# Will this change to a Trainium2 kernel pass its check?

The kernel runs 3 model parts in a row (bertl, olmo1, exaone) on the 8 cores of one Trainium2 chip. It is written with Tile and Bass and kept as a source tree under src/, which a build step joins into one file. The check builds it, runs it in the instruction-level simulator with the race detector on, and compares the outputs with a reference. The source before the change passes.

## The change

~~~diff
--- a/src/bertl/attend.py
+++ b/src/bertl/attend.py
@@ -15,17 +15,18 @@
     return ins
 def run(k):
     nc, t, bank = k.nc, k.t, k.bank
-    soft = Softmax(k, lambda u: 384, [bank[1:3], bank[3:5]], [bank[7], bank[0]], t["b_p"], t["b_sm"], t["b_inv"])
+    soft = Softmax(k, lambda u: 384, [bank[1:3], bank[3:5]], [bank[0], bank[7]], t["b_p"], t["b_sm"], t["b_inv"])
     made, mixed = k.pe[2:4]
     out_ve, out_ac = k.ve[3], k.ac[1]
-    ve = {n: i + 1 for i, n in enumerate(("q0", "v0", "x3", "x5", "q1", "v1"))}
+    ve = {n: i + 1 for i, n in enumerate(("q0", "x3", "x5", "v0", "q1", "v1"))}
     ac = {n: i + 1 for i, n in enumerate(("k0", "x4", "k1", "r0", "r1"))}
-    at = {n: i + 1 for i, n in enumerate(("q0", "k0", "v0", "x3", "x4", "x5", "q1", "k1", "v1"))}
+    at = {n: i + 1 for i, n in enumerate(("q0", "k0", "x3", "x4", "x5", "v0", "q1", "k1", "v1"))}
     po, ro = (bank[5], bank[1]), (bank[6], bank[2])
     def score(u):
         b, i = divmod(u, 3)
         soft.room(u)
-        fill(k, soft.sbank[u % 2][0], 2)
+        if u > 3:
+            fill(k, soft.sbank[u % 2][0], 1)
         for h in range(2):
             e = slice(h * 64, h * 64 + 64)
             ins = nc.tensor.matmul(soft.sbank[u % 2][h][:, 0:384], t[f"b_qt{b}"][e, i * P : (i + 1) * P], t[f"b_kt{b}"][e, :], start=True, stop=True)
@@ -43,39 +44,41 @@
     with k.section("b_attend") as ends:
         made.up(project(k, "q", 0, bank[5]))
         made.up(project(k, "k", 0, bank[6]))
-        made.up(values(k, 0, bank[7]))
+        made.up(flip(k, 3, bank[0][:].bitcast(BF)))
         nc.tensor.wait_ge(out_ve.sem, ve["q0"])
         nc.tensor.wait_ge(out_ac.sem, ac["k0"])
         score(0)
         score(1)
-        made.up(flip(k, 3, bank[0][:].bitcast(BF)))
         made.up(flip(k, 4, bank[5][:].bitcast(BF)))
         made.up(flip(k, 5, bank[6][:].bitcast(BF)))
-        nc.tensor.wait_ge(out_ve.sem, ve["v0"])
+        made.up(values(k, 0, bank[7]))
+        nc.tensor.wait_ge(out_ve.sem, ve["x3"])
         soft.turn(0)
         score(2)
         nc.tensor.wait_ge(out_ve.sem, ve["x5"])
         nc.tensor.wait_ge(out_ac.sem, ac["x4"])
-        made.up(project(k, "q", 1, bank[0]))
+        made.up(project(k, "q", 1, bank[6]))
+        nc.tensor.wait_ge(out_ve.sem, ve["v0"])
+        soft.turn(1)
         made.up(project(k, "k", 1, bank[5]))
+        soft.turn(2)
         nc.tensor.wait_ge(out_ve.sem, ve["q1"])
-        soft.turn(1)
         nc.tensor.wait_ge(out_ac.sem, ac["k1"])
         score(3)
+        score(4)
         made.up(values(k, 1, bank[6]))
-        for u in range(2, N):
-            soft.turn(u)
-            if u + 2 < N:
-                score(u + 2)
-            if u == 3:
-                nc.tensor.wait_ge(out_ve.sem, ve["v1"])
-                nc.tensor.wait_ge(soft.recip.sem, 3)
-                mix(0)
+        soft.turn(3)
+        score(5)
+        nc.tensor.wait_ge(out_ve.sem, ve["v1"])
+        nc.tensor.wait_ge(soft.recip.sem, 3)
+        mix(0)
+        soft.turn(4)
+        soft.turn(5)
         nc.tensor.wait_ge(soft.recip.sem, N)
         mix(1)
         def queries(b):
             nc.vector.wait_ge(made.sem, at[f"q{b}"])
-            out_ve.up(nc.vector.tensor_scalar(t[f"b_qt{b}"][:], bank[0 if b else 5][:, 0:384], t["b_bq"][:], 0.125, ALU.add, ALU.mult))
+            out_ve.up(nc.vector.tensor_scalar(t[f"b_qt{b}"][:], bank[6 if b else 5][:, 0:384], t["b_bq"][:], 0.125, ALU.add, ALU.mult))
         def keep_values(b):
             nc.vector.wait_ge(made.sem, at[f"v{b}"])
             out_ve.up(nc.vector.tensor_tensor(t[f"b_v{b}"][:], bank[6 if b else 7][:, 0:384].rearrange("p (i c) -> p i c", i=3), t["b_bv"][:].unsqueeze(1).to_broadcast([P, 3, P]), ALU.add))
@@ -93,26 +96,30 @@
                 src, by = (x[:, lo:hi].rearrange("p (s c) -> p s c", s=s1 - s0) for x in (po[b], t[f"b_r{b}"]))
                 k.ve[4].up(nc.vector.tensor_tensor(t["b_mix"][:, s0:s1, c0:c1], src, by, ALU.mult))
         queries(0)
+        keep_x(nc.vector, nc.vector.tensor_copy, out_ve, 3, bank[0])
         soft.best(0)
+        soft.best(1)
+        keep_x(nc.vector, nc.vector.tensor_copy, out_ve, 5, bank[6])
+        soft.inverse(0)
         keep_values(0)
-        keep_x(nc.vector, nc.vector.tensor_copy, out_ve, 3, bank[0])
-        soft.best(1)
-        soft.inverse(0)
-        keep_x(nc.vector, nc.vector.tensor_copy, out_ve, 5, bank[6])
         copy(0)
         soft.best(2)
         soft.inverse(1)
         queries(1)
         copy(1)
-        for u in range(3, N):
-            soft.best(u)
-            soft.inverse(u - 1)
-            copy(u - 1)
-            if u == 3:
-                keep_values(1)
+        soft.inverse(2)
+        copy(2)
+        soft.best(3)
+        soft.best(4)
+        keep_values(1)
+        soft.inverse(3)
+        copy(3)
+        soft.best(5)
+        soft.inverse(4)
+        copy(4)
         send_mix(0)
-        soft.inverse(N - 1)
-        copy(N - 1)
+        soft.inverse(5)
+        copy(5)
         send_mix(1)
         def keys(b):
             nc.scalar.wait_ge(made.sem, at[f"k{b}"])
@@ -121,10 +128,9 @@
             nc.scalar.wait_ge(mixed.sem, b + 1)
             out_ac.up(nc.scalar.copy(t[f"b_r{b}"][:], ro[b][:, 0:384]))
         keys(0)
-        soft.expo(0)
         keep_x(nc.scalar, nc.scalar.copy, out_ac, 4, bank[5])
-        soft.expo(1)
-        soft.expo(2)
+        for u in range(3):
+            soft.expo(u)
         keys(1)
         for u in range(3, N):
             soft.expo(u)
--- a/src/bertl/loads.py
+++ b/src/bertl/loads.py
@@ -11,10 +11,10 @@
         k.nc.gpsimd.dma_start(out=t[f"b_b{n}"][:], in_=k.ins[f"bertl_b_{n}"][:].unsqueeze(1))
     k.nc.gpsimd.dma_start(out=t["b_bv"][:], in_=k.ins["bertl_b_v"][:].partition_broadcast(P))
     k.nc.gpsimd.dma_start(out=t["b_bup"][:], in_=k.ins["bertl_b_up"][:].rearrange("(p j) -> p j", p=P))
-def second(k):
+def second(k, gate):
     t, pid = k.t, k.nc.sync.partition_id()
     wo = k.ins["bertl_w_o"][:, :].rearrange("(r p) c -> p r c", p=P)
-    k.stream.feed("b_wo", [(t[f"b_wo{i}"], [(t[f"b_wo{i}"][:], wo[:, 2 * i : 2 * i + 2, :])]) for i in range(4)])
+    k.stream.feed("b_wo", [(t[f"b_wo{i}"], [(t[f"b_wo{i}"][:], wo[:, 2 * i : 2 * i + 2, :])]) for i in range(4)], gate=gate)
     for lo, hi, first in ((0, 64, 256), (64, 96, 0)):
         k.nc.sync.dma_start(out=t["b_xo"][lo:hi, :], in_=k.ins["bertl_x"][bass.ds(pid * (hi - lo) + first, hi - lo), :])
     k.stream.feed("b_wup", [(t["b_wup"], [(t["b_wup"][:], k.ins["bertl_w_up"][:, :].rearrange("(k p) c -> p k c", p=P))])])
--- a/src/common/exchange.py
+++ b/src/common/exchange.py
@@ -1,10 +1,8 @@
 from contextlib import contextmanager
-from concourse import mybir
-from concourse.replica_groups import get_cc_xor_peer_info
 from src.common.base import GROUP
 @contextmanager
-def meeting(k, recvs, stream=None, extra=0):
-    with k.tc.collective(replica_groups=GROUP, shared_outs=[r[:] for r in recvs], sems=len(recvs) + extra, stream=stream) as cc:
+def meeting(k, recvs, stream=None):
+    with k.tc.collective(replica_groups=GROUP, shared_outs=[r[:] for r in recvs], sems=len(recvs), stream=stream) as cc:
         yield cc
 def scatter(cc, i, recv, send):
     n = cc.remote_dma_broadcast_einops(recv, send, remote_sem=cc.sems[i], rearrange="R p S f -> S p R f")
@@ -15,15 +13,4 @@
 def gather_dram(cc, i, recv, send):
     n = cc.remote_dma_broadcast_einops(recv, send, remote_sem=cc.sems[i], repeat="R p f -> S R p f")
     cc.wait_inc(cc.sems[i], n, acquire=[recv])
-def who(k, cc, base, send):
-    for arm in k.tc.SwitchCoreId([mybir.EngineType.Pool], n=128):
-        rank = arm.logical % 8
-        if rank:
-            peer = get_cc_xor_peer_info(arm.logical, rank)
-            cc.remote_sem_update(cc.sems[base + rank], pid=peer.peer_pid, routing_id=peer.peer_routing_id, dma_engine_mask=peer.peer_dma_mask, release_for_reading=[send])
-        else:
-            cc.wait_entry_barrier(synchronizes=[])
-            for r in range(1, 8):
-                n = get_cc_xor_peer_info(arm.logical ^ r, r).peer_dma_mask.bit_count()
-                cc.wait_inc(cc.sems[base + r], n, acquire_for_writing=[send])
 
--- a/src/exaone/close.py
+++ b/src/exaone/close.py
@@ -3,7 +3,7 @@
 def run(k):
     nc, t = k.nc, k.t
     pe, ve = k.pe[3], k.ve[3]
-    pair = [k.bank[4], k.bank[5]]
+    pair = [k.bank[5], k.bank[1]]
     with k.section("e_close") as ends:
         for c in range(16):
             ins = nc.tensor.transpose(pair[c // 8][:].bitcast(BF)[0:16, c % 8 * P : (c % 8 + 1) * P], t["e_x1h"][:, c * 16 : (c + 1) * 16], t["ident"][:])
--- a/src/olmo1/close.py
+++ b/src/olmo1/close.py
@@ -5,7 +5,7 @@
 def run(k, name, half):
     nc, t = k.nc, k.t
     pe, ve = k.pe[3], k.ve[3]
-    bank, src = k.bank[7 if name == "A" else 6], t[f"o_yg{half}"][:].rearrange("p r (b c) -> p r b c", c=32)
+    bank, src = k.bank[7 if name == "A" else 4], t[f"o_yg{half}"][:].rearrange("p r (b c) -> p r b c", c=32)
     part = slice(64 * half, 64 * half + 64)
     with k.section(f"o_close{name}{half}") as ends:
         for b in range(4):
--- a/src/olmo1/ffn.py
+++ b/src/olmo1/ffn.py
@@ -6,14 +6,26 @@
         at = b * P + q * 32
         ins = k.nc.tensor.matmul(bank[:, 0:256], k.t[f"o_w{n}{kt // 2}"][:, kt % 2, j * P : (j + 1) * P], k.t[f"o_hg{name}"][:, :, at : at + 32], start=kt == 0, stop=kt == 15)
     return ins
+def several(k, name, n, blocks, banks, made):
+    first = None
+    for kt in range(16):
+        q, b = divmod(kt, 4)
+        at = b * P + q * 32
+        for j, bank in zip(blocks, banks):
+            ins = k.nc.tensor.matmul(bank[:, 0:256], k.t[f"o_w{n}{kt // 2}"][:, kt % 2, j * P : (j + 1) * P], k.t[f"o_hg{name}"][:, :, at : at + 32], start=kt == 0, stop=kt == 15)
+            first = first or ins
+            if kt == 15:
+                made.up(ins)
+    return first
 def gates_first(k, name):
     nc, t = k.nc, k.t
     made, acted, done = k.pe[0], k.ac[0], k.ve[0]
     with k.section(f"o_gates{name}") as ends:
+        k.pe[1].up(several(k, name, "g", range(4), k.bank[0:4], made))
         for j in range(8):
             if j >= 4:
                 nc.tensor.wait_ge(acted.sem, j - 3)
-            made.up(project(k, name, "g", j, k.bank[j % 4]))
+                made.up(project(k, name, "g", j, k.bank[j % 4]))
             nc.scalar.wait_ge(made.sem, j + 1)
             acted.up(nc.scalar.activation(t["o_sgA"][:, j, :], k.bank[j % 4][:, 0:256], ACT.Silu))
         end(ends, made, *(t[f"o_wg{i}"] for i in range(8)))
--- a/src/olmo1/plan.py
+++ b/src/olmo1/plan.py
@@ -1,7 +1,7 @@
 from src.common.arena import KB
 from src.common.base import BF, F32, P
 def table():
-    raw = (("q", 19, "start", "b_out"), ("k", 139, "b_up", "b_close"), ("v", 131, "b_close", "e_keys"))
+    raw = (("q", 111, "b_up", "b_close"), ("k", 139, "b_up", "b_close"), ("v", 131, "b_close", "e_keys"))
     rows = [(f"o_raw{n}", at * KB, (P, 16, 256), BF, first, last) for n, at, first, last in raw]
     rows += [("o_wf", 163 * KB, (P, 8, 768), BF, "b_out", "o_qkv"), ("o_fold", 127 * KB, (P, 4, 256), F32, "b_out", "e_keys")]
     rows += [(f"o_cs{i}", (179 + i) * KB, (P, 4, P), BF, "start", "b_flip") for i in range(2)]
--- a/src/schedule.py
+++ b/src/schedule.py
@@ -3,7 +3,7 @@
 from src.bertl.config import GROUPS
 from src.common import consts
 from src.common.base import BF
-from src.common.exchange import gather, meeting, scatter, who
+from src.common.exchange import gather, meeting, scatter
 from src.common.first import Stores, to_first
 from src.common.warm import bridge
 from src.exaone import attend as e_attend, close as e_close, ffn as e_ffn, keys as e_keys, loads as e_loads, out as e_out
@@ -26,29 +26,24 @@
     consts.make(k.nc, t)
     b_loads.vectors(k)
     o_loads.first(k)
-    b_loads.second(k)
-    o_loads.projections(k, "q")
+    b_loads.second(k, gate=(k.pe[2], 2))
     bridge(k, 7, 14)
     b_flip.run(k)
     b_attend.run(k)
     o_tables.run(k)
     bridge(k, 7, 10)
-    with meeting(k, [t["b_got"]], extra=8) as m:
-        who(k, m, 1, t["b_mix"][:])
+    with meeting(k, [t["b_got"]]) as m:
         scatter(m, 0, t["b_got"][:], t["b_mix"][:])
     b_out.spread(k, ("g_a", "b_a"))
-    o_fold.run(k, "q")
     b_out.project(k)
-    with meeting(k, [t["b_xgA"], t["b_xgB"]], extra=8) as m:
+    with meeting(k, [t["b_xgA"], t["b_xgB"]]) as m:
         for i, (n, g) in enumerate(GROUPS):
             b_out.norm(k, n, g)
-            if n == "A":
-                who(k, m, 2, t["b_x1tA"][:])
             gather(m, i, t[f"b_xg{n}"][:], t[f"b_x1t{n}"][:])
     b_out.spread(k, ("g_m", "b_m"))
     bridge(k, 7, 16)
-    e_loads.past(k, "k", gate=(k.pe[0], 1))
-    o_loads.projections(k, "k")
+    o_loads.projections(k, "qk", gate=(k.pe[0], 1))
+    e_loads.past(k, "k")
     b_ffn.up(k, "A")
     with meeting(k, [t["b_ygA"], t["b_ygB"]]) as m:
         for i, n in enumerate("AB"):
@@ -56,13 +51,12 @@
                 b_ffn.up(k, n)
             b_ffn.down(k, n)
             scatter(m, i, t[f"b_yg{n}"][:], t[f"b_yp{n}"][:])
-    o_fold.run(k, "k")
+            o_fold.run(k, "qk"[i])
     o_loads.projections(k, "v", gate=(k.pe[1], 1))
     o_loads.output(k, 0, 3)
     b_close.run(k, "A")
-    with meeting(k, [t["o_ng"]], extra=8) as m:
+    with meeting(k, [t["o_ng"]]) as m:
         o_enter.run(k)
-        who(k, m, 1, t["o_nt"][:])
         gather(m, 0, t["o_ng"][:], t["o_nt"][:])
     b_close.run(k, "B")
     o_enter.residual(k)
@@ -72,7 +66,7 @@
 def olmo1(k):
     t = k.t
     o_loads.output(k, 3, 16, gate=(k.pe[0], 1))
-    o_loads.hidden(k, "g", 0, 3)
+    o_loads.hidden(k, "g", 0, 4)
     o_qkv.run(k)
     y0 = {n: k.nc.dram_tensor(f"y0{n}", [8, 128, g.width], BF) for n, g in GROUPS}
     with meeting(k, list(y0.values()), "first0") as m:
@@ -80,21 +74,18 @@
             to_first(k, m, i, y0[n][:, :, :], lambda r: [(y0[n][r, :, :], t[f"b_y0{n}"][:])])
     o_loads.gain(k)
     o_attend.run(k)
-    with meeting(k, [t["o_got"]], extra=8) as m:
-        who(k, m, 1, t["o_mix"][:])
+    with meeting(k, [t["o_got"]]) as m:
         scatter(m, 0, t["o_got"][:].rearrange("p r h c -> p r (h c)"), t["o_mix"][:].rearrange("p s h c -> p s (h c)"))
     o_out.spread(k)
     bridge(k, 7, 12)
-    o_loads.hidden(k, "g", 3, 8, gate=(k.pe[1], 1))
     o_out.project(k)
-    with meeting(k, [t["o_hgA"], t["o_hgB"]], extra=8) as m:
+    with meeting(k, [t["o_hgA"], t["o_hgB"]]) as m:
         for i, n in enumerate("AB"):
             o_out.norm(k, n)
-            if n == "A":
-                who(k, m, 2, t["o_htA"][:])
             gather(m, i, t[f"o_hg{n}"][:], t[f"o_ht{n}"][:])
     bridge(k, 6, 14)
-    o_loads.hidden(k, "u", 0, 8, gate=(k.pe[0], 1))
+    o_loads.hidden(k, "g", 4, 8, gate=(k.pe[1], 1))
+    o_loads.hidden(k, "u", 0, 8)
     o_loads.down(k)
     e_loads.attention(k)
     e_loads.past(k, "v")
~~~

## Review

The diff reorders b_attend, swaps the banks handed to Softmax, and moves score, turn and copy on the engines. This read of src/bertl/attend.py asks which bank each old matmul and flip uses and what each one waits for, so that the new order can be set against it.

~~~text
$ cat -n src/bertl/attend.py | sed -n '1,80p'
1	from src.bertl.flip import flip, target
2	from src.common.base import ACT, ALU, BF, P
3	from src.common.order import end
4	from src.common.softmax import Softmax
5	from src.common.warm import fill
6	N = 6
7	def project(k, w, b, bank):
8	    for kt in range(8):
9	        ins = k.nc.tensor.matmul(bank[:, 0:384], k.t[f"b_w{w}"][:, kt, :], k.t[f"b_xt{b}"][:, kt, :], start=kt == 0, stop=kt == 7)
10	    return ins
11	def values(k, b, bank):
12	    for i in range(3):
13	        for kt in range(8):
14	            ins = k.nc.tensor.matmul(bank[:, i * P : (i + 1) * P], k.t[f"b_xt{b}"][:, kt, i * P : (i + 1) * P], k.t["b_wv"][:, kt, :], start=kt == 0, stop=kt == 7)
15	    return ins
16	def run(k):
17	    nc, t, bank = k.nc, k.t, k.bank
18	    soft = Softmax(k, lambda u: 384, [bank[1:3], bank[3:5]], [bank[7], bank[0]], t["b_p"], t["b_sm"], t["b_inv"])
19	    made, mixed = k.pe[2:4]
20	    out_ve, out_ac = k.ve[3], k.ac[1]
21	    ve = {n: i + 1 for i, n in enumerate(("q0", "v0", "x3", "x5", "q1", "v1"))}
22	    ac = {n: i + 1 for i, n in enumerate(("k0", "x4", "k1", "r0", "r1"))}
23	    at = {n: i + 1 for i, n in enumerate(("q0", "k0", "v0", "x3", "x4", "x5", "q1", "k1", "v1"))}
24	    po, ro = (bank[5], bank[1]), (bank[6], bank[2])
25	    def score(u):
26	        b, i = divmod(u, 3)
27	        soft.room(u)
28	        fill(k, soft.sbank[u % 2][0], 2)
29	        for h in range(2):
30	            e = slice(h * 64, h * 64 + 64)
31	            ins = nc.tensor.matmul(soft.sbank[u % 2][h][:, 0:384], t[f"b_qt{b}"][e, i * P : (i + 1) * P], t[f"b_kt{b}"][e, :], start=True, stop=True)
32	        soft.scored.up(ins)
33	    def mix(b):
34	        nc.tensor.wait_ge(soft.copied.sem, 3 * b + 3)
35	        for h in range(2):
36	            e = slice(h * 64, h * 64 + 64)
37	            for j in range(3):
38	                nc.tensor.matmul(po[b][e, 0:384], t[f"b_v{b}"][:, j, e], t[f"b_pT{b}"][:, h, j, :], start=j == 0, stop=j == 2)
39	        for i in range(3):
40	            for h in range(2):
41	                ins = soft.spread(ro[b][h * 64 : h * 64 + 64, i * P : (i + 1) * P], 3 * b + i, h)
42	        mixed.up(ins)
43	    with k.section("b_attend") as ends:
44	        made.up(project(k, "q", 0, bank[5]))
45	        made.up(project(k, "k", 0, bank[6]))
46	        made.up(values(k, 0, bank[7]))
47	        nc.tensor.wait_ge(out_ve.sem, ve["q0"])
48	        nc.tensor.wait_ge(out_ac.sem, ac["k0"])
49	        score(0)
50	        score(1)
51	        made.up(flip(k, 3, bank[0][:].bitcast(BF)))
52	        made.up(flip(k, 4, bank[5][:].bitcast(BF)))
53	        made.up(flip(k, 5, bank[6][:].bitcast(BF)))
54	        nc.tensor.wait_ge(out_ve.sem, ve["v0"])
55	        soft.turn(0)
56	        score(2)
57	        nc.tensor.wait_ge(out_ve.sem, ve["x5"])
58	        nc.tensor.wait_ge(out_ac.sem, ac["x4"])
59	        made.up(project(k, "q", 1, bank[0]))
60	        made.up(project(k, "k", 1, bank[5]))
61	        nc.tensor.wait_ge(out_ve.sem, ve["q1"])
62	        soft.turn(1)
63	        nc.tensor.wait_ge(out_ac.sem, ac["k1"])
64	        score(3)
65	        made.up(values(k, 1, bank[6]))
66	        for u in range(2, N):
67	            soft.turn(u)
68	            if u + 2 < N:
69	                score(u + 2)
70	            if u == 3:
71	                nc.tensor.wait_ge(out_ve.sem, ve["v1"])
72	                nc.tensor.wait_ge(soft.recip.sem, 3)
73	                mix(0)
74	        nc.tensor.wait_ge(soft.recip.sem, N)
75	        mix(1)
76	        def queries(b):
77	            nc.vector.wait_ge(made.sem, at[f"q{b}"])
78	            out_ve.up(nc.vector.tensor_scalar(t[f"b_qt{b}"][:], bank[0 if b else 5][:, 0:384], t["b_bq"][:], 0.125, ALU.add, ALU.mult))
79	        def keep_values(b):
80	            nc.vector.wait_ge(made.sem, at[f"v{b}"])
~~~

Old lines 44 to 75 show the order of the tensor engine's calls in the section; the new run also moves turn(2) ahead of score(3), where turn(1) stood already, puts a wait on x3 in place of the one on v0 before turn(0), and moves the v0 wait to before turn(1). Line 4 names src/common/softmax.py; this read asks what room, turn, best, expo, inverse and spread wait for, and which banks the turned tiles take.

~~~text
$ cat -n src/common/softmax.py | sed -n '1,60p'
1	from src.common.base import ACT, ALU, BF, P, X
2	class Softmax:
3	    def __init__(self, k, width, sbank, tbank, p, sm, inv):
4	        self.k, self.width, self.sbank, self.tbank, self.p, self.sm, self.inv = k, width, sbank, tbank, p, sm, inv
5	        self.scored, self.flipped = k.pe[0:2]
6	        self.maxed, self.recip, self.copied = k.ve[0:3]
7	        self.exped = k.ac[0]
8	    def room(self, u):
9	        if u >= 2:
10	            self.k.nc.tensor.wait_ge(self.exped.sem, 2 * u - 2)
11	    def best(self, u):
12	        nc, m = self.k.nc, self.width(u)
13	        nc.vector.wait_ge(self.scored.sem, u + 1)
14	        if u >= 2:
15	            nc.vector.wait_ge(self.exped.sem, 2 * u - 2)
16	        for h in range(2):
17	            self.maxed.up(nc.vector.tensor_reduce(self.sm[:, u % 2, h : h + 1], self.sbank[u % 2][h][:, 0:m], X, ALU.max, negate=True))
18	    def expo(self, u):
19	        nc, m = self.k.nc, self.width(u)
20	        if u >= 2:
21	            nc.scalar.wait_ge(self.flipped.sem, u - 1)
22	            nc.scalar.wait_ge(self.recip.sem, u - 1)
23	        for h in range(2):
24	            nc.scalar.wait_ge(self.maxed.sem, 2 * u + h + 1)
25	            sums = self.sm[:, u % 2, 2 + h : 3 + h]
26	            self.exped.up(nc.scalar.activation(self.p[:, u % 2, h, 0:m], self.sbank[u % 2][h][:, 0:m], ACT.Exp, bias=self.sm[:, u % 2, h : h + 1], scale=1.0, accum_out=sums))
27	    def inverse(self, u):
28	        nc = self.k.nc
29	        nc.vector.wait_ge(self.exped.sem, 2 * u + 2)
30	        with nc.allow_low_precision(reason="operand of a matmul with the identity"):
31	            self.recip.up(nc.vector.reciprocal(self.inv[:, u, :], self.sm[:, u % 2, 2:4]))
32	    def turn(self, u):
33	        nc, m = self.k.nc, self.width(u)
34	        nc.tensor.wait_ge(self.exped.sem, 2 * u + 2)
35	        if u >= 2:
36	            nc.tensor.wait_ge(self.copied.sem, u - 1)
37	        bank = self.tbank[u % 2][:].bitcast(BF)
38	        for h in range(2):
39	            for j in range(0, m, P):
40	                ins = nc.tensor.transpose(bank[:, h * m + j : h * m + j + P], self.p[:, u % 2, h, j : j + P], self.k.t["ident"][:])
41	        self.flipped.up(ins)
42	    def copy(self, u, out):
43	        nc, m = self.k.nc, self.width(u)
44	        nc.vector.wait_ge(self.flipped.sem, u + 1)
45	        self.copied.up(nc.vector.tensor_copy(out, self.tbank[u % 2][:].bitcast(BF)[:, 0 : 2 * m].rearrange("p (h j c) -> p h j c", h=2, c=P)))
46	    def spread(self, out, u, h):
47	        lhs = self.inv[:, u, h : h + 1].to_broadcast([P, out.shape[0]])
48	        return self.k.nc.tensor.matmul(out, lhs, self.k.t["ident"][:], start=True, stop=True, skip_group_check=True)
~~~

From unit 2 on, Softmax waits on exped before a score bank is refilled and on copied before a turn bank is rewritten, and in the new order bank[0] is reached by turn(0) only behind x3 and bank[7] by turn(1) behind v0. The diff also adds a gate on pe[2] to k.stream.feed; this grep asks where feed, gate and the section end are defined.

~~~text
$ grep -rnE 'gate|def feed|def end\(|def section|k\.pe\[|k\.pe\b|clear|k\.stream|class Sem|def up\(' src
src/olmo1/tables.py:5:    pe, ve = k.pe[0], k.ve[0]
src/olmo1/close.py:7:    pe, ve = k.pe[3], k.ve[3]
src/olmo1/enter.py:7:    ve, pe = k.ve[3], k.pe[3]
src/olmo1/ffn.py:9:def gates_first(k, name):
src/olmo1/ffn.py:11:    made, acted, done = k.pe[0], k.ac[0], k.ve[0]
src/olmo1/ffn.py:12:    with k.section(f"o_gates{name}") as ends:
src/olmo1/ffn.py:28:def gate_up(k, name, lo, hi):
src/olmo1/ffn.py:30:    made = {"g": k.pe[0], "u": k.pe[1]}
src/olmo1/ffn.py:61:    made, by_ve, by_ac = k.pe[2], k.ve[1], k.ac[1]
src/olmo1/loads.py:10:def projections(k, names, gate=None):
src/olmo1/loads.py:11:    k.stream.feed("o_raw", [(k.t[f"o_raw{n}"], [(k.t[f"o_raw{n}"][:], k.ins[f"olmo1_w_{n}"][:, :].rearrange("(k p) c -> p k c", p=P))]) for n in names], gate=gate)
src/olmo1/loads.py:12:def output(k, lo, hi, gate=None):
src/olmo1/loads.py:14:    k.stream.feed(f"o_wo{lo}", [(k.t[f"o_wo{i}"], [(k.t[f"o_wo{i}"][:], wo[i * P : (i + 1) * P, :])]) for i in range(lo, hi)], gate=gate, piece=1024)
src/olmo1/loads.py:15:def hidden(k, n, lo, hi, gate=None):
src/olmo1/loads.py:16:    src = k.ins["olmo1_w_gate" if n == "g" else "olmo1_w_up"]
src/olmo1/loads.py:17:    k.stream.feed(f"o_w{n}{lo}", [(k.t[f"o_w{n}{i}"], [(k.t[f"o_w{n}{i}"][:], src[i * 256 : (i + 1) * 256, :].rearrange("(k p) c -> p k c", p=P))]) for i in range(lo, hi)], gate=gate)
src/olmo1/loads.py:19:    k.stream.feed("o_vec", [(k.t["o_vec"], [(k.t["o_vec"][:], k.ins["olmo1_g_m"][:].rearrange("(q c) -> q c", q=G.parts))])])
src/olmo1/loads.py:20:def down(k, gate=None):
src/olmo1/loads.py:22:    k.stream.feed("o_wd", [(k.t[f"o_wd{j}"], [(k.t[f"o_wd{j}"][:], wd[j * P : (j + 1) * P, :])]) for j in range(8)], gate=gate, piece=1024)
src/olmo1/attend.py:11:    mixed, kept, scaled = k.pe[2], k.ac[1], k.ve[3]
src/olmo1/qkv.py:7:    made, swapped, valued, _ = k.pe
src/olmo1/out.py:6:    nc, t, made = k.nc, k.t, k.pe[0]
src/olmo1/out.py:17:                    k.pe[1].up(ins)
src/olmo1/out.py:25:    ve, pe, kept = k.ve[3], k.pe[3], k.ac[3]
src/main.py:7:COLS = {"bertl": "w_q w_k w_v w_up", "olmo1": "w_q w_k w_v w_gate w_up", "exaone": "w_q w_k w_v w_gate w_up"}
src/main.py:18:        k.stream = Stream(k)
src/bertl/flip.py:11:    flipped, by_ve, by_ac = k.pe[0], k.ve[0], k.ac[0]
src/bertl/close.py:7:    ve, pe = k.ve[3], k.pe[3]
src/bertl/close.py:21:                    k.pe[1].up(ins)
src/bertl/ffn.py:4:def up(k, name):
src/bertl/ffn.py:6:    made, done = k.pe[0], k.ac[0]
src/bertl/ffn.py:22:    made, by_ve, by_ac = k.pe[1], k.ve[0], k.ac[1]
src/bertl/loads.py:9:        k.stream.feed("b_first", [(t[n], [(t[n][:], loads[n])]) for n in names], queue)
src/bertl/loads.py:17:    k.stream.feed("b_wo", [(t[f"b_wo{i}"], [(t[f"b_wo{i}"][:], wo[:, 2 * i : 2 * i + 2, :])]) for i in range(4)])
src/bertl/loads.py:20:    k.stream.feed("b_wup", [(t["b_wup"], [(t["b_wup"][:], k.ins["bertl_w_up"][:, :].rearrange("(k p) c -> p k c", p=P))])])
src/bertl/loads.py:21:    k.stream.feed("b_wdn", [(t["b_wdn"], [(t["b_wdn"][:], k.ins["bertl_w_down"][:, :].rearrange("(p j) c -> p j c", p=P))])])
src/bertl/attend.py:19:    made, mixed = k.pe[2:4]
src/bertl/out.py:6:    nc, t, made = k.nc, k.t, k.pe[0]
src/bertl/out.py:20:                    k.pe[1].up(ins)
src/bertl/out.py:29:    ve, pe = k.ve[3], k.pe[3]
(89 lines in all)
~~~

The list stopped at 40 of 89 lines and did not reach the definition of feed or end, but src/main.py line 18 builds Stream(k), and src/bertl/flip.py line 11 shows b_flip counts its flips on k.pe[0]. Main.py probably names the module of Stream; what does src/common/stream.py, likely its home, do with a gate and which queue waits on it?

~~~text
$ cat -n src/common/stream.py | sed -n '1,50p'
1	RING = 24
2	class Stream:
3	    def __init__(self, k):
4	        self.k, self.i = k, 0
5	        self.sems = [k.tc.alloc_semaphore(f"load{i}") for i in range(RING)]
6	    def feed(self, name, loads, queue=None, gate=None, piece=65536):
7	        nc = self.k.nc
8	        queue = queue or nc.sync
9	        for i in range(0, len(loads), RING):
10	            done = {}
11	            with self.k.tc.tile_critical(name=f"{name}{i}", done=done):
12	                if gate and not i:
13	                    queue.wait_ge(gate[0].sem, gate[0].past + gate[0].n + gate[1])
14	                for tensor, parts in loads[i : i + RING]:
15	                    sem = self.sems[self.i % RING]
16	                    self.i += 1
17	                    for dst, src in parts:
18	                        queue.dma_start(out=dst, in_=src, max_dma_last_dim=piece).then_inc(sem, 16)
19	                    done[sem, 16 * len(parts)] = [tensor[:]]
~~~

Stream.feed makes nc.sync wait for past plus n plus the gate at build time, so b_wo waits for the second increment of k.pe[2] after that point, and load semaphores repeat after 24 loads. Line 3 of attend.py names src/common/order.py, where end lives; how do past and n move?

~~~text
$ cat -n src/common/order.py | sed -n '1,60p'
1	from contextlib import contextmanager
2	class Count:
3	    def __init__(self, tc, name):
4	        self.sem, self.n, self.past = tc.alloc_semaphore(name), 0, 0
5	    def up(self, ins, by=1):
6	        ins.then_inc(self.sem, by)
7	        self.n += by
8	        return self.n
9	class Kit:
10	    def __init__(self, tc, ins, outs):
11	        self.tc, self.nc, self.ins, self.outs = tc, tc.nc, ins, outs
12	        for name, n in (("pe", 4), ("ac", 4), ("ve", 5), ("po", 3)):
13	            setattr(self, name, [Count(tc, f"{name}{i}") for i in range(n)])
14	        self.counts = [*self.pe, *self.ac, *self.ve, *self.po]
15	        self.t = {}
16	    @contextmanager
17	    def section(self, name):
18	        for c in self.counts:
19	            c.past, c.n = c.past + c.n, 0
20	        ends, done = [], {}
21	        with self.tc.tile_critical(name=name, done=done):
22	            yield ends
23	            for c in self.counts:
24	                if c.n:
25	                    done[c.sem, c.n] = []
26	            for c, n, tensors in ends:
27	                done.setdefault((c.sem, n), []).extend(x[:] for x in tensors)
28	def end(ends, count, *tensors, at=None):
29	    ends.append((count, count.n if at is None else at, tensors))
30	def after(engine, count):
31	    engine.wait_ge(count.sem, count.n)
~~~

In order.py section adds n to past and sets n to 0, so past plus n does not fall. Open: o_rawq now sits at 111 KB from b_up to b_close (16 by 256 BF, 8 KB), and o_wg3 loads earlier. This grep asks which rows in all plans lie at 111 to 119 KB and where o_wg3 lies.

~~~text
$ grep -rnE KB src
src/olmo1/plan.py:1:from src.common.arena import KB
src/olmo1/plan.py:5:    rows = [(f"o_raw{n}", at * KB, (P, 16, 256), BF, first, last) for n, at, first, last in raw]
src/olmo1/plan.py:6:    rows += [("o_wf", 163 * KB, (P, 8, 768), BF, "b_out", "o_qkv"), ("o_fold", 127 * KB, (P, 4, 256), F32, "b_out", "e_keys")]
src/olmo1/plan.py:7:    rows += [(f"o_cs{i}", (179 + i) * KB, (P, 4, P), BF, "start", "b_flip") for i in range(2)]
src/olmo1/plan.py:8:    rows += [("vecs", 181 * KB, (48, P), BF, "start", "b_flip"), ("cols", 205 * KB + 512, (P, 48), F32, "b_flip", "end")]
src/olmo1/plan.py:9:    rows += [("o_cst", 193 * KB, (P, 2, 512), BF, "b_flip", "o_qkv")]
src/olmo1/plan.py:10:    rows += [("o_n0", 96 * KB, (P, 512), BF, "b_close", "o_enter"), ("o_nt", 97 * KB, (P, 512), BF, "b_close", "o_enter")]
src/olmo1/plan.py:11:    rows += [("o_ng", 175 * KB, (P, 8, 512), BF, "o_enter", "o_qkv")]
src/olmo1/plan.py:12:    rows += [("o_rope", 183 * KB, (P, 4, 512), BF, "o_qkv", "o_qkv")]
src/olmo1/plan.py:13:    rows += [(f"o_{n}{h}", (187 + 2 * h + i) * KB, (P, 512), BF, "o_qkv", "o_attend") for h in range(2) for i, n in enumerate("qk")]
src/olmo1/plan.py:14:    rows += [("o_v", 191 * KB, (P, 4, 256), BF, "o_qkv", "o_attend")]
src/olmo1/plan.py:15:    rows += [("o_p", 183 * KB, (P, 2, 2, 512), BF, "o_attend", "o_attend"), ("o_pT", 163 * KB, (P, 2, 2, 512), BF, "o_attend", "o_attend")]
src/olmo1/plan.py:16:    rows += [(f"o_r{h}", (195 + h) * KB, (P, 512), BF, "o_attend", "o_attend") for h in range(2)]
src/olmo1/plan.py:17:    rows += [("o_mix", 198 * KB, (P, 8, 2, 64), BF, "o_attend", "o_out"), ("o_got", 200 * KB, (P, 8, 2, 64), BF, "o_attend", "o_out")]
src/olmo1/plan.py:18:    rows += [("o_sm", 205 * KB + 704, (P, 2, 4), F32, "o_attend", "o_attend"), ("o_inv", 205 * KB + 736, (P, 4, 2), BF, "o_attend", "o_attend")]
src/olmo1/plan.py:19:    rows += [("o_st0", 205 * KB + 768, (P, 12), F32, "b_close", "o_enter")]
src/olmo1/plan.py:20:    rows += [(f"o_wo{i}", (99 + 4 * i) * KB, (P, 2048), BF, "b_close" if i < 3 else "o_qkv", "o_out") for i in range(16)]
src/olmo1/plan.py:21:    rows += [(f"o_wg{i}", (35 + 4 * i) * KB, (P, 2, 1024), BF, "o_qkv", "o_upB") for i in range(8)]
src/olmo1/plan.py:22:    rows += [(f"o_wu{i}", (67 + 4 * i) * KB, (P, 2, 1024), BF, "o_ffnA", "o_upB") for i in range(8)]
src/olmo1/plan.py:23:    rows += [(f"o_wd{j}", (99 + 4 * j) * KB, (P, 2048), BF, "o_ffnA", "o_downB") for j in range(8)]
src/olmo1/plan.py:24:    rows += [("o_gm", 175 * KB, (P, 512), BF, "o_attend", "o_out"), ("o_vec", 197 * KB, (4, 512), BF, "o_qkv", "o_out"), ("o_hid", 131 * KB, (P, 8, 256), BF, "o_ffnA", "o_downB")]
src/olmo1/plan.py:25:    rows += [("o_u", 195 * KB, (P, 512), F32, "o_out", "o_out")]
src/olmo1/plan.py:26:    rows += [("o_sgA", 163 * KB, (P, 8, 256), BF, "o_ffnA", "o_ffnA")]
src/olmo1/plan.py:27:    rows += [("o_sg", 163 * KB, (P, 2, 256), BF, "o_closeA", "o_upB")]
src/olmo1/plan.py:30:            (f"o_yd{n}", (202 + i) * KB, (P, 512), BF, "o_enter", "o_out"),
src/olmo1/plan.py:31:            (f"o_x1{n}", (167 + 2 * i) * KB, (P, 512), F32, "o_out", "o_close" + n),
src/olmo1/plan.py:32:            (f"o_h2{n}", (171 + i) * KB, (P, 512), BF, "o_out", "o_out"),
src/olmo1/plan.py:33:            (f"o_ht{n}", (173 + i) * KB, (P, 512), BF, "o_out", "o_ffnA"),
src/olmo1/plan.py:34:            (f"o_hg{n}", (176 + 8 * i) * KB, (P, 8, 512), BF, "o_out", "o_ffnA" if n == "A" else "o_upB"),
src/olmo1/plan.py:35:            (f"o_st{n}", 205 * KB + 832 + 64 * i, (P, 12), F32, "o_out", "o_out"),
src/olmo1/plan.py:37:    rows += [("o_y1A", 164 * KB, (P, 512), BF, "o_closeA", "end"), ("o_allA", 51 * KB, (P, 8, 512), BF, "e_out", "end")]
src/olmo1/plan.py:39:        rows += [(f"o_allB{i}", (59 + 16 * i) * KB, (P, 8, 512), BF, "e_out", "end")]
src/olmo1/plan.py:40:        rows += [(f"o_yp{i}", (135 + 4 * i) * KB, (P, 8, 256), BF, "o_ffnA", "o_closeB"), (f"o_yg{i}", (143 + 4 * i) * KB, (P, 8, 256), BF, "o_ffnA", "o_closeB")]
src/bertl/plan.py:2:from src.common.arena import KB
src/bertl/plan.py:5:    rows = [(f"b_x{i}", (99 + 2 * i) * KB, (P, 1024), BF, "start", "b_flip") for i in range(6)]
src/bertl/plan.py:6:    rows += [(f"b_xt{b}", (111 + 6 * b) * KB, (P, 8, 384), BF, "b_flip", "b_attend") for b in range(2)]
src/bertl/plan.py:7:    rows += [(f"b_w{n}", (123 + 2 * i) * KB, (P, 8, P), BF, "start", "b_attend") for i, n in enumerate("qkv")]
src/bertl/plan.py:9:        rows += [(f"b_{n}t{b}", 129 * KB + 768 * (2 * i + b), (P, 384), BF, "b_qkv", "b_attend") for i, n in enumerate("qk")]
src/bertl/plan.py:10:        rows += [(f"b_v{b}", 132 * KB + 768 * b, (P, 3, P), BF, "b_qkv", "b_attend")]
src/bertl/plan.py:11:        rows += [(f"b_r{b}", 145 * KB + 512 + 768 * b, (P, 384), BF, "b_attend", "b_attend")]
(82 lines in all)
~~~

Printed rows put b_xt0 and b_xt1 at 111 to 123 KB until b_attend, o_wo3 at 111 KB from o_qkv on, and o_wg0 to o_wg7 at 35 to 67 KB from o_qkv in every case; the list stopped at 40 of 82 lines. What else does src/bertl/plan.py put between 111 and 119 KB in b_up to b_close?

~~~text
$ cat -n src/bertl/plan.py | sed -n '1,60p'
1	from src.bertl.config import GROUPS, SPREAD
2	from src.common.arena import KB
3	from src.common.base import BF, F32, P
4	def table():
5	    rows = [(f"b_x{i}", (99 + 2 * i) * KB, (P, 1024), BF, "start", "b_flip") for i in range(6)]
6	    rows += [(f"b_xt{b}", (111 + 6 * b) * KB, (P, 8, 384), BF, "b_flip", "b_attend") for b in range(2)]
7	    rows += [(f"b_w{n}", (123 + 2 * i) * KB, (P, 8, P), BF, "start", "b_attend") for i, n in enumerate("qkv")]
8	    for b in range(2):
9	        rows += [(f"b_{n}t{b}", 129 * KB + 768 * (2 * i + b), (P, 384), BF, "b_qkv", "b_attend") for i, n in enumerate("qk")]
10	        rows += [(f"b_v{b}", 132 * KB + 768 * b, (P, 3, P), BF, "b_qkv", "b_attend")]
11	        rows += [(f"b_r{b}", 145 * KB + 512 + 768 * b, (P, 384), BF, "b_attend", "b_attend")]
12	        rows += [(f"b_pT{b}", 136 * KB + 512 + 4608 * b, (P, 2, 3, 384), BF, "b_attend", "b_attend")]
13	    rows += [("b_p", 133 * KB + 512, (P, 2, 2, 384), BF, "b_attend", "b_attend"), ("b_sm", 192 * KB + 512, (P, 2, 4), F32, "b_attend", "b_attend"), ("b_inv", 192 * KB + 544, (P, 6, 2), BF, "b_attend", "b_attend")]
14	    rows += [(f"b_wo{i}", (147 + 4 * i) * KB, (P, 2, 1024), BF, "start", "b_out") for i in range(4)]
15	    for i, n in enumerate(SPREAD):
16	        rows += [(f"b_{n}A", (183 + i) * KB, (P, 512), BF, "b_attend", "b_close"), (f"b_{n}B", 187 * KB + 512 * i, (P, 256), BF, "b_attend", "b_close")]
17	    rows += [("b_vecA", 3 * KB, (2, 6, 512), BF, "start", "b_close"), ("b_vecB", 9 * KB, (4, 6, 256), BF, "start", "b_close")]
18	    rows += [("b_xo", 189 * KB, (96, 1024), BF, "start", "b_out")]
19	    rows += [(f"b_b{n}", 192 * KB + 32 * i, (P, 4 if n == "up" else 1), F32, "start", "b_down") for i, n in enumerate(("q", "k", "up"))]
20	    rows += [("b_bv", 192 * KB + 256, (P, P), BF, "start", "b_attend")]
21	    rows += [("b_mix", 199 * KB + 512, (P, 8, 96), BF, "b_attend", "b_out"), ("b_got", 201 * KB, (P, 8, 96), BF, "b_attend", "b_out")]
22	    rows += [("b_wup", 35 * KB, (P, 8, 512), BF, "start", "b_down"), ("b_wdn", 43 * KB, (P, 4, 1024), BF, "start", "b_down")]
23	    for n, g in GROUPS:
24	        a = n == "A"
25	        size = g.width * 2
26	        rows += [
27	            (f"b_z{n}", (195 if a else 197) * KB, (P, g.width), F32, "b_out", "b_close"),
28	            (f"b_xg{n}", (51 if a else 59) * KB, (P, 8, g.width), BF, "b_out", "b_down"),
29	            (f"b_hid{n}", (63 if a else 67) * KB, (P, 4, 8 * g.tok), BF, "b_up", "b_down"),
30	            (f"b_x1{n}", 93 * KB + (0 if a else 1024), (P, g.width), BF, "b_out", "b_close"),
31	            (f"b_x1t{n}", 94 * KB + (512 if a else 1536), (P, g.width), BF, "b_out", "b_up"),
32	            (f"b_st{n}", 98 * KB + (0 if a else 64), (P, 12), F32, "b_out", "b_close"),
33	            (f"b_y0{n}", 204 * KB + (0 if a else 1024), (P, g.width), BF, "b_close", "o_out"),
34	        ]
35	    for i, (n, g) in enumerate(GROUPS):
36	        rows += [(f"b_yp{n}", (69 + 8 * i) * KB, (P, 8, 8 * g.tok), BF, "b_down", "b_close")]
37	        rows += [(f"b_yg{n}", (81 + 8 * i) * KB, (P, 8, 8 * g.tok), BF, "b_down", "b_close")]
38	    return rows
~~~

Bertl rows leave 111 to 119 KB free after b_attend. New hazard named from the diff: o_wg4 to o_wg7 wait on pe[1], and the first matmul of o_gates, which itself reads o_wg0, is what now raises it. This grep asks where tile_critical is defined.

~~~text
$ grep -rnE 'tile_critical|class .*Critical|critical.*(wait|entry|dep)' lib/concourse
(library or docs, not printed)
~~~

The grep pointed to lib/concourse/tile_rust.pyi lines 847 and 849 for wait_critical_data_deps and tile_critical. This read there asks whether a section opens behind its input tiles or each instruction waits for its own, because the gate on pe[1] turns on that.

~~~text
$ cat -n lib/concourse/tile_rust.pyi | sed -n '840,912p'
(library or docs, not printed)
~~~

The stub shows signatures without saying where a section waits, so that question is open. The section form with done= was read in order.py and stream.py; this grep in docs asks what the pages say of the wait of a tile_critical body on its inputs, at entry or per instruction.

~~~text
$ grep -rnE 'tile_critical.*(done|wait|engine|instruction|input|enter|first)|first (use|touch|instruction|reader).*(wait|section)|done=|inside the (body|section)|the body' docs
(library or docs, not printed)
~~~

docs/trainium-docs/programming-models/02-tile.md says at line 153 that, in a section with done=, Tile holds an instruction of the body until preceding work on that instruction's own tensors is done, and holds later code that depends on what the body did with a listed tile until that tile's listed value is reached; lines 155 to 160 name cases with further waits, and line 169 leaves the order of the body's instructions among themselves to the kernel. So the first o_gates matmul needs not all of o_wg, and the values listed by b_attend must still be true. Which tiles and banks does attend.py list with which counts?

~~~text
$ cat -n src/bertl/attend.py | sed -n '79,158p'
79	        def keep_values(b):
80	            nc.vector.wait_ge(made.sem, at[f"v{b}"])
81	            out_ve.up(nc.vector.tensor_tensor(t[f"b_v{b}"][:], bank[6 if b else 7][:, 0:384].rearrange("p (i c) -> p i c", i=3), t["b_bv"][:].unsqueeze(1).to_broadcast([P, 3, P]), ALU.add))
82	        def keep_x(engine, copy, count, i, src):
83	            engine.wait_ge(made.sem, at[f"x{i}"])
84	            count.up(copy(target(k, i), src[:].bitcast(BF).rearrange("p (k c) -> p k c", k=8)))
85	        def copy(u):
86	            b, i = divmod(u, 3)
87	            soft.copy(u, t[f"b_pT{b}"][:, :, :, i * P : (i + 1) * P])
88	        def send_mix(b):
89	            nc.vector.wait_ge(mixed.sem, b + 1)
90	            nc.vector.wait_ge(out_ac.sem, ac[f"r{b}"])
91	            parts = ((0, 8, 64, 96, 0, 256), (0, 2, 0, 64, 256, 384)) if b == 0 else ((2, 8, 0, 64, 0, 384),)
92	            for s0, s1, c0, c1, lo, hi in parts:
93	                src, by = (x[:, lo:hi].rearrange("p (s c) -> p s c", s=s1 - s0) for x in (po[b], t[f"b_r{b}"]))
94	                k.ve[4].up(nc.vector.tensor_tensor(t["b_mix"][:, s0:s1, c0:c1], src, by, ALU.mult))
95	        queries(0)
96	        soft.best(0)
97	        keep_values(0)
98	        keep_x(nc.vector, nc.vector.tensor_copy, out_ve, 3, bank[0])
99	        soft.best(1)
100	        soft.inverse(0)
101	        keep_x(nc.vector, nc.vector.tensor_copy, out_ve, 5, bank[6])
102	        copy(0)
103	        soft.best(2)
104	        soft.inverse(1)
105	        queries(1)
106	        copy(1)
107	        for u in range(3, N):
108	            soft.best(u)
109	            soft.inverse(u - 1)
110	            copy(u - 1)
111	            if u == 3:
112	                keep_values(1)
113	        send_mix(0)
114	        soft.inverse(N - 1)
115	        copy(N - 1)
116	        send_mix(1)
117	        def keys(b):
118	            nc.scalar.wait_ge(made.sem, at[f"k{b}"])
119	            out_ac.up(nc.scalar.activation(t[f"b_kt{b}"][:], bank[5 if b else 6][:, 0:384], ACT.Identity, bias=t["b_bk"][:], scale=1.0))
120	        def keep_inverse(b):
121	            nc.scalar.wait_ge(mixed.sem, b + 1)
122	            out_ac.up(nc.scalar.copy(t[f"b_r{b}"][:], ro[b][:, 0:384]))
123	        keys(0)
124	        soft.expo(0)
125	        keep_x(nc.scalar, nc.scalar.copy, out_ac, 4, bank[5])
126	        soft.expo(1)
127	        soft.expo(2)
128	        keys(1)
129	        for u in range(3, N):
130	            soft.expo(u)
131	        keep_inverse(0)
132	        keep_inverse(1)
133	        end(ends, made, t["b_wq"], t["b_wk"], t["b_wv"], t["b_xt0"], t["b_xt1"], *(t[f"b_x{i}"] for i in (3, 4, 5)))
134	        end(ends, mixed, *(t[f"b_{n}{b}"] for n in ("qt", "kt", "v", "pT") for b in range(2)), t["ident"], t["zero"], t["b_p"], t["b_inv"])
135	        end(ends, out_ac, t["b_bk"], bank[2], bank[6])
136	        end(ends, out_ve, t["b_bq"], t["b_bv"])
137	        end(ends, soft.copied, bank[0], bank[7])
138	        end(ends, soft.exped, bank[3], bank[4], t["b_sm"])
139	        end(ends, soft.recip, t["b_sm"])
140	        end(ends, k.ve[4], t["b_mix"], t["b_r0"], t["b_r1"], bank[1], bank[5])
~~~

Attend lines 133 to 140 list bank[6] at out_ac, bank[0] and bank[7] at copied and bank[5] at the last send_mix, which fit the new order. Open: other rows at 111 to 119 KB, calls that still pass extra= or who, and whether the closes list their new banks. Which lines place exaone tiles, call who or end with a pair or bank?

~~~text
$ grep -rnE '"e_.*KB|who\(|extra=|\(\(".", [0-9]+|\("(ident|zero)", |end\(ends.*(pair|, bank\)|, bank,)' src
src/olmo1/close.py:20:        end(ends, ve, t[f"o_allB{half}" if name == "B" else "o_y1A"], bank, t[f"o_x1{name}"])
src/olmo1/plan.py:4:    raw = (("q", 19, "start", "b_out"), ("k", 139, "b_up", "b_close"), ("v", 131, "b_close", "e_keys"))
src/olmo1/out.py:10:        for name, col in (("A", 0), ("B", 32)):
src/olmo1/out.py:19:            end(ends, made, bank, t[f"o_yd{name}"])
src/olmo1/out.py:35:        end(ends, kept, x1, bank)
src/bertl/close.py:27:        end(ends, ve, z, y0, tmp, bank, sbank, t[f"b_g_m{name}"], t[f"b_b_m{name}"], t["eps5"])
src/bertl/out.py:22:            end(ends, made, bank, t[f"b_vec{name}"], t[f"sel{g.parts}"])
src/bertl/out.py:37:        end(ends, ve, z, x1, tmp, t[f"b_x1t{name}"], bank, sbank, fbank, t[f"b_g_a{name}"], t[f"b_b_a{name}"], t["eps5"])
src/schedule.py:36:    with meeting(k, [t["b_got"]], extra=8) as m:
src/schedule.py:37:        who(k, m, 1, t["b_mix"][:])
src/schedule.py:42:    with meeting(k, [t["b_xgA"], t["b_xgB"]], extra=8) as m:
src/schedule.py:46:                who(k, m, 2, t["b_x1tA"][:])
src/schedule.py:63:    with meeting(k, [t["o_ng"]], extra=8) as m:
src/schedule.py:65:        who(k, m, 1, t["o_nt"][:])
src/schedule.py:83:    with meeting(k, [t["o_got"]], extra=8) as m:
src/schedule.py:84:        who(k, m, 1, t["o_mix"][:])
src/schedule.py:90:    with meeting(k, [t["o_hgA"], t["o_hgB"]], extra=8) as m:
src/schedule.py:94:                who(k, m, 2, t["o_htA"][:])
src/common/consts.py:3:    ("ident", 0, (P, P), BF),
src/common/consts.py:14:    ("zero", 2944, (P, 1), BF),
src/common/consts.py:29:    for name in ("zero", "ident", "causal", "swap", "mean2", "mean4", "eye16"):
src/common/consts.py:34:    bands("ident", (0,), 1.0)
src/common/exchange.py:6:def meeting(k, recvs, stream=None, extra=0):
src/common/exchange.py:18:def who(k, cc, base, send):
src/exaone/close.py:15:        end(ends, ve, t["e_row"], *pair)
src/exaone/plan.py:4:    rows = [(f"e_kp{i}", (19 + 4 * i) * KB, (P, 4, 8, 64), BF, "b_up", "e_keys") for i in range(4)]
src/exaone/plan.py:5:    rows += [(f"e_kT{i}", (3 + 4 * i) * KB, (P, 4, 512), BF, "e_keys", "e_attend") for i in range(4)]
src/exaone/plan.py:6:    rows += [(f"e_vp{i}", (19 + 4 * i) * KB, (P, 4, 8, 64), BF, "o_ffnA", "e_mix") for i in range(4)]
src/exaone/plan.py:7:    rows += [("e_w", 151 * KB, (P, 16, 384), BF, "o_ffnA", "e_qkv"), ("e_wo", 192 * KB, (P, 2, 2048), BF, "o_ffnA", "e_out")]
src/exaone/plan.py:8:    rows += [("e_wg", 3 * KB, (P, 16, 512), BF, "e_flip", "e_ffn"), *((f"e_wu{i}", (151 + 4 * i if i < 3 else 19) * KB, (P, 4, 512), BF, "e_attend" if i < 3 else "o_upB", "e_ffn") for i in range(4))]
src/exaone/plan.py:9:    rows += [("e_wd", 35 * KB, (P, 4, 2048), BF, "e_out", "e_close"), ("e_row", 67 * KB, (16, 2, P, 8), BF, "e_close", "e_close")]
src/exaone/plan.py:10:    rows += [("e_xs", 166 * KB, (P, 256), BF, "o_closeA", "e_qkv"), ("e_xg", 176 * KB, (P, 8, 256), BF, "o_closeA", "e_qkv")]
src/exaone/plan.py:11:    rows += [("e_gqk", 171 * KB, (16, 5, 64), BF, "o_closeA", "e_qkv"), ("e_cs", 171 * KB + 640, (16, 2, 32), BF, "o_closeA", "e_qkv")]
src/exaone/plan.py:12:    rows += [("e_q", 180 * KB, (16, 5, 64), F32, "e_qkv", "e_qkv"), ("e_sq", 181 * KB + 256, (16, 5, 64), F32, "e_qkv", "e_qkv")]
src/exaone/plan.py:13:    rows += [("e_qd", 182 * KB + 512, (16, 5, 2, 64), BF, "e_qkv", "e_attend"), ("e_rs", 166 * KB + 512, (16, 8), F32, "e_qkv", "e_qkv")]
src/exaone/plan.py:14:    rows += [("e_vn", 166 * KB + 544, (16, 64), BF, "e_qkv", "e_mix"), ("e_qT", 205 * KB, (P, 5, 16), BF, "e_attend", "e_attend")]
src/exaone/plan.py:15:    rows += [("e_qb", 200 * KB, (P, 16, 16, 4), BF, "e_attend", "e_attend"), ("e_p", 202 * KB, (64, 2, 4, P), BF, "e_attend", "e_flip")]
src/exaone/plan.py:16:    rows += [("e_pT", 204 * KB, (P, 8, 64), BF, "e_flip", "e_mix"), ("e_sm", 166 * KB + 672, (64, 8), F32, "e_attend", "e_attend")]
src/exaone/plan.py:17:    rows += [("e_pnm", 166 * KB + 704, (64, 16), BF, "e_attend", "e_flip"), ("e_pn", 166 * KB + 736, (16, 64), BF, "e_flip", "e_mix")]
src/exaone/plan.py:18:    rows += [("e_mT", 166 * KB + 864, (P, 2, 16), BF, "e_mix", "e_out")]
(51 lines in all)
~~~

The grep showed no exaone row at 111 to 119 KB (e_kp begins at 19 KB), lists who and extra= in src/schedule.py and src/common/exchange.py, where the diff removes them, and shows both closes ending with the variables pair and bank. The fold body, load-semaphore reuse and entry barrier stay unread. Does the check agree that the kernel passes?

## Verdict

1. The change reorders b_attend, gates b_wo, moves o_rawq, gates o_wg4 to o_wg7 on o_gates, and drops who.
2. Attend, banks: before, v0 guarded bank[7] at turn(0). Now x3 guards bank[0] before turn(0), v0 guards bank[7] before turn(1), x5 guards bank[6] before q1, x4 guards bank[5] before k1, q1 guards bank[6] before v1. Later turns wait on copied, scores on exped (softmax.py 8-10, 32-36).
3. Attend, cycles: turn(2) needs exped 6 and copied 1; expo(2) needs flipped 1, recip 1 and best(2), all placed ahead. turn(3) needs best(3), which follows copy(2), already flipped. mix(0) needs v1, recip 3 and copied 3, all before send_mix(0). Counts in made, out_ve and the listed ends (attend.py 133-140) agree.
4. The b_wo gate needs past plus n plus 2 on pe[2].
5. o_rawq at 111 KB, 8 KB long, follows b_xt0 and b_xt1 (until b_attend) and precedes o_wo3 (from o_qkv); no printed row overlaps it.
6. Heaviest risk: o_wg4 to o_wg7 wait for the first o_gates matmul. It reads o_wg0, and by 02-tile.md line 153 Tile holds an instruction of a body with done= for preceding work on that instruction's own tensors (lines 155 to 160 name further waits), so it likely fires.
7. Open: the entry barrier without who, the fold body, load-semaphore reuse; each likely harmless.

Forecast: passes.

## The check

~~~text
tile_stack_bertl_olmo1_exaone.py: 41 modules, 1605 lines
Relative error of output 0 in the simulator: 3.507e-03
Relative error of output 1 in the simulator: 6.198e-03
Relative error of output 2 in the simulator: 9.166e-03
1 passed
~~~

## What the pass rests on

The check passed, with relative errors 3.507e-03, 6.198e-03 and 9.166e-03. In the changed order best(0) and best(1) precede keep_values(0) on the vector engine, so exped 4 does not imply that v0 was read from bank[7]. Does removing the v0 wait before turn(1) make the race detector report bank[7]?

The tensor engine's wait for v0 before turn(1) keeps the transposes into bank[7] behind keep_values(0), which reads the projected values there on the vector engine. turn(1) itself waits for exped 4 alone; expo(1) follows best(1), which now stands ahead of keep_values(0), and the x5 wait also stands ahead of it. Without the v0 wait nothing read so far orders that bank[7] read before the turn(1) write, so the race detector should report a write after read conflict between these engines.

~~~diff
--- a/src/bertl/attend.py
+++ b/src/bertl/attend.py
@@ -58,7 +58,6 @@
         nc.tensor.wait_ge(out_ve.sem, ve["x5"])
         nc.tensor.wait_ge(out_ac.sem, ac["x4"])
         made.up(project(k, "q", 1, bank[6]))
-        nc.tensor.wait_ge(out_ve.sem, ve["v0"])
         soft.turn(1)
         made.up(project(k, "k", 1, bank[5]))
         soft.turn(2)
~~~

Likely a data race: RaceCondition on PSUM bank 7 in b_attend, between the vector read in keep_values(0), attend.py line 81 before the change, and the tensor transpose of turn(1) in softmax.py line 40.

~~~text
tile_stack_bertl_olmo1_exaone.py: 41 modules, 1604 lines
E   concourse.bass_interp.WorkerRaceCondition: Worker process crashed during simulation: 1 (exit code 1), 2 (exit code 1), 3 (exit code 1), 4 (exit code 1), 5 (exit code 1), 6 (exit code 1), 7 (exit code 1), 8 (exit code 1)
E   Worker 1 raised bass_rust.PsumBankConflict: PSUM bank conflict (core 0): PE WRITE(bank7) and the earlier DVE READ(bank7) both use PSUM bank 7, partitions 0-31, and nothing orders them: the earlier instruction is DVE instruction #11 and engine PE is only synchronized with DVE instructions through #9. Two engines may not access one 2048-byte PSUM bank within the same 32-partition quadrant at the same time, reads included and whether or not their bytes overlap (here partitions 0-127 on DVE and 0-127 on PE): the bank is one single-ported RAM per partition and the hardware does not arbitrate. On trn2 the NEFF runs to completion and NRT reports TRAINIUM_NC_ERROR_TYPE_PSUM_COLLISION (NRT_EXEC_COMPLETED_WITH_ERR, code 1004), a colliding read can return corrupted data and a colliding Activation or DVE write is mostly dropped; measured for every pairing of a PE write, an Activation read or write and a DVE read or write in one block, clean across quadrants and across banks. Order the two with a semaphore wait, or put them on different banks. (neuron-cc's scheduler fences such pairs, in a pa
E   Prior Instruction I-730 : DVE TensorTensor wait:S[DMASW2_88]>=16 out=[dt.bfloat16@timed_kernel/b_v0_122_set:[[384, 128], [1, 384]]] in=[dt.float32@bank7_set:[[512, 128], [1, 384]], dt.bfloat16@timed_kernel/b_bv_151_set:[[128, 128], [0, 3], [1, 128]]] op=AluOpType.add  update:S[ve3]++1 layer=timed_kernel
E   Current Instruction I-603 :  PE Matmult wait:S[ac0]>=5 out=[dt.bfloat16@bank7_set:[[1024, 128], [1, 128]]] in=[dt.bfloat16@timed_kernel/ident_94_set:[[128, 128], [1, 128]], dt.bfloat16@timed_kernel/b_p_130_set+768:[[1536, 128], [1, 128]]] start_tensor_calc=True stop_tensor_calc=True is_transpose=True tile_size=(128, 128) tile_position=(0, 0)  layer=timed_kernel
E   Prior READ AP: PhysicalAccessPattern(ap=[[512, 128], [1, 384]], offset=0, dtype=dt.float32, dynamic_ap_info=None, memref='bank7', memsetref='bank7_set', shape_register=None, bass_ap=None)
E   Current WRITE AP: PhysicalAccessPattern(ap=[[1024, 128], [1, 128]], offset=0, dtype=dt.bfloat16, dynamic_ap_info=None, memref='bank7', memsetref='bank7_set', shape_register=None, bass_ap=None)
E   Prior Instruction Traceback:
E     File "test_sim_stack_bertl_olmo1_exaone.py", line 1161, in test_tile_stack_bertl_olmo1_exaone
E       _rtest()
E     File "test_sim_stack_bertl_olmo1_exaone.py", line 867, in test_tile_stack_bertl_olmo1_exaone
E       _ret = tile_stack_bertl_olmo1_exaone_kernel(tc, ins, outs)
E     File "src/main.py:22, in tile_stack_bertl_olmo1_exaone_kernel
E       schedule__run(k)
E     File "src/schedule.py:20, in schedule__run
E       schedule__bertl(k)
E     File "src/schedule.py:32, in schedule__bertl
E       bertl_attend__run(k)
E     File "src/bertl/attend.py:103, in bertl_attend__run
E       keep_values(0)
E     File "src/bertl/attend.py:83, in keep_values
E       out_ve.up(nc.vector.tensor_tensor(t[f"b_v{b}"][:], bank[6 if b else 7][:, 0:384].rearrange("p (i c) -> p i c", i=3), t["b_bv"][:].unsqueeze(1).to_broadcast([common_base__P, 3, common_base__P]), common_base__ALU.add))
E   Current Instruction Traceback:
E     File "test_sim_stack_bertl_olmo1_exaone.py", line 1161, in test_tile_stack_bertl_olmo1_exaone
E       _rtest()
E     File "test_sim_stack_bertl_olmo1_exaone.py", line 867, in test_tile_stack_bertl_olmo1_exaone
E       _ret = tile_stack_bertl_olmo1_exaone_kernel(tc, ins, outs)
E     File "src/main.py:22, in tile_stack_bertl_olmo1_exaone_kernel
E       schedule__run(k)
E     File "src/schedule.py:20, in schedule__run
E       schedule__bertl(k)
E     File "src/schedule.py:32, in schedule__bertl
E       bertl_attend__run(k)
E     File "src/bertl/attend.py:61, in bertl_attend__run
E       soft.turn(1)
E     File "src/common/softmax.py:40, in turn
E       ins = nc.tensor.transpose(bank[:, h * m + j : h * m + j + common_base__P], self.p[:, u % 2, h, j : j + common_base__P], self.k.t["ident"][:])
E   (The other workers' errors are in this exception's `raised`, and on stderr.)
1 failed
~~~

## Why

In the changed src/bertl/attend.py, values(k, 0, bank[7]) fills bank[7], keep_values(0) reads it on the vector engine, and turn(1) writes transposes into it. The tensor engine's wait for out_ve to reach v0 puts that read first. turn(1) itself waits for exped 4, which needs best(1); both best(1) and the x5 copy stand ahead of keep_values(0). With the v0 wait the check passed; without it the run failed on bank 7, PE being synchronized with DVE only through #9 while the read was #11. The runs do not isolate the other parts of the change.

The try's forecast named RaceCondition; worker 1 raised PsumBankConflict, for the forecast pair of instructions.

Before and after the change, a v0 wait stood ahead of the first turn into bank[7] and the check passed; without it the changed kernel failed.

Read before the verdict: src/bertl/attend.py:1-80, src/common/softmax.py:1-60, src/common/stream.py:1-50, src/common/order.py:1-60, src/bertl/plan.py:1-60, lib/concourse/tile_rust.pyi:840-912, src/bertl/attend.py:79-158.
